# Will this change to a Trainium2 kernel pass its check?

The kernel runs 3 model parts in a row (beit, qwen317, starcoder3) on the 8 cores of one Trainium2 chip. It is written with Tile and Bass and kept as a source tree under src/, which a build step joins into one file. The check builds it, runs it in the instruction-level simulator with the race detector on, and compares the outputs with a reference. The source before the change passes.

## The change

~~~diff
--- a/src/beit/ln1.py
+++ b/src/beit/ln1.py
@@ -6,7 +6,7 @@
 SEMS = ("l_z", "l_st", "l_hn", "l_tr", "l_ev", "l_qk", "l_v", "l_qe", "l_ve")
 def dve(k):
     nc, s = k.nc.vector, k.sem
-    x, h, bn, mv, rs = k.sb("b_x"), k.sb("b_h"), k.sb("b_bn"), k.sb("b_mv"), k.sb("b_rs")
+    x, bn, mv = k.sb("b_x"), k.sb("b_bn"), k.sb("b_mv")
     for i in range(TILES + 4):
         if i < TILES:
             stream.landed(k, nc, load.X[i])
@@ -14,14 +14,11 @@
                 nc.bn_stats(out=bn[:, i, c, :], in_=x[:, i, c * 512 : (c + 1) * 512]).then_inc(s["l_st"], 1)
             nc.wait_ge(s["l_st"], 2 * i + 2)
             nc.bn_aggr(out=mv[:, i, :], in_=bn[:, i, :, :]).then_inc(s["stat"], 1)
-        if 1 <= i <= TILES:
-            n = i - 1
-            nc.wait_ge(s["root"], ROOT_LN1 + n + 1)
-            nc.reciprocal(rs[:, n : n + 1], rs[:, n : n + 1]).then_inc(s["flip"], 1)
-            nc.wait_ge(s["flip"], ROOT_LN1 + n + 1)
-            nc.tensor_scalar(h[:, n, :], x[:, n, :], mv[:, n, 0:1], rs[:, n : n + 1], SUB, MUL).then_inc(s["l_hn"], 1)
         if i == 0:
             fold.first_dve(k)
+            normalize(k, 0)
+        if 2 <= i <= TILES:
+            normalize(k, i - 1)
         if i == 3:
             fold.bias_dve(k)
         if i == 4:
@@ -35,6 +32,12 @@
             if n == 0:
                 nc.wait_ge(s["w_d"], 5)
             nc.tensor_tensor(k.sb("b_v")[:, n, :], k.bank(6 + n % 2)[:, 0:128], k.sb("b_bvb")[:], ADD).then_inc(s["l_ve"], 1)
+def normalize(k, n):
+    nc, s, rs = k.nc.vector, k.sem, k.sb("b_rs")[:, n : n + 1]
+    nc.wait_ge(s["root"], ROOT_LN1 + n + 1)
+    nc.reciprocal(rs, rs).then_inc(s["flip"], 1)
+    nc.wait_ge(s["flip"], ROOT_LN1 + n + 1)
+    nc.tensor_scalar(k.sb("b_h")[:, n, :], k.sb("b_x")[:, n, :], k.sb("b_mv")[:, n, 0:1], rs, SUB, MUL).then_inc(s["l_hn"], 1)
 def zeros_dve(k):
     for head in range(2):
         other = slice(64 - head * 64, 128 - head * 64)
@@ -45,7 +48,7 @@
         if i < TILES:
             nc.wait_ge(s["stat"], STAT_LN1 + i + 1)
             nc.activation(k.sb("b_rs")[:, i : i + 1], k.sb("b_mv")[:, i, 1:2], ACT.Sqrt, bias=k.sb("eps6")[:]).then_inc(s["root"], 1)
-        if i == 1:
+        if i == 0:
             fold.scale_act(k)
         if 2 <= i <= TILES + 1:
             n = i - 2
--- a/src/main.py
+++ b/src/main.py
@@ -45,7 +45,7 @@
         k.y1_all = nc.dram_tensor("y1_all", [256, 2048], BF)
         k.y2_all = nc.dram_tensor("y2_all", [256, 3072], BF)
         k.sem = sems.take(tc, LOCAL, REMOTE)
-        used = [n for n in plan.tensors if n not in second.FIRST_USED]
+        used = [n for n in plan.tensors if n not in (*second.FIRST_USED, *third.FIRST_USED)]
         end1, end2, end3 = (k.sem[f"end{n}"] for n in (1, 2, 3))
         with tc.tile_critical(name="attention", done={(end1, 1): k.memory(used), (end1, 2): [k.y0_all[:, :]]}):
             first.sp(k)
@@ -53,20 +53,19 @@
             first.act(k)
             first.dve(k)
             first.pool(k)
-        nc.sync.dma_start(out=outs[0][:, :], in_=k.y0_all[:, :])
-        with tc.tile_critical(name="hidden", done={(end2, 1): k.memory(second.USED), (end2, 2): [k.y1_all[:, :], k.y2_all[:, :]]}):
+        with tc.tile_critical(name="hidden", done={(end2, 1): k.memory(second.USED), (end2, 2): [k.y1_all[:, :]]}):
             second.sp(k)
             second.pe(k)
             second.act(k)
             second.dve(k)
             second.pool(k)
         nc.sync.dma_start(out=outs[1][:, :], in_=k.y1_all[:, :])
-        nc.sync.dma_start(out=outs[2][0:128, :], in_=k.y2_all[0:128, :])
+        nc.sync.dma_start(out=outs[0][:, :], in_=k.y0_all[:, :])
         with tc.tile_critical(name="last", done={(end3, 1): [*k.memory(third.USED), k.y2_all[:, :]]}):
             third.sp(k)
             third.pe(k)
             third.act(k)
             third.dve(k)
             third.pool(k)
-        nc.sync.dma_start(out=outs[2][128:256, :], in_=k.y2_all[128:256, :])
+        nc.sync.dma_start(out=outs[2][:, :], in_=k.y2_all[:, :])
 
--- a/src/qwen/load.py
+++ b/src/qwen/load.py
@@ -7,7 +7,7 @@
 END = WDOWN + 6
 SEMS = ("q_small_in",)
 def loads(k):
-    mixed, normed, handed = (("a_in", 80),), (("h_in3", 16),), (("y_in1", 16),)
+    mixed, normed, handed = (("a_in", 80),), (("h_in3", 16),), (("y_in1", 16), ("ss_in1", 16))
     gate_up = (mixed, mixed, normed, normed, handed, handed)
     out = []
     for name, lo, n in (("q", 0, 256), ("k", 256, 128), ("v", 384, 128)):
--- a/src/sections/first.py
+++ b/src/sections/first.py
@@ -23,20 +23,16 @@
         b_mlp.down_pe(k, a)
         if a in (2, 3):
             b_tail.reduce_pe(k, a - 2)
+        if a in (3, 4):
+            b_tail.square_pe(k, a - 3)
     q_qkv.pe(k, 0, 0, 16)
-    for a in (0, 1):
-        b_tail.square_pe(k, a)
     for a in (2, 3, 4):
         b_tail.reduce_pe(k, a)
-    for a in (0, 1):
-        b_tail.rows_pe(k, a)
     q_qkv.pe(k, 1, 0, 8)
     q_attn.turn_pe(k, 0)
     q_qkv.pe(k, 1, 8, 12)
     q_attn.scores_pe(k, 0)
     q_qkv.pe(k, 1, 12, 16)
-    for a in (2, 3, 4):
-        b_tail.rows_pe(k, a)
     q_attn.weights_pe(k, 0)
     q_attn.mix_pe(k, 0)
     q_oproj.pe(k, 0)
@@ -45,6 +41,8 @@
     q_attn.weights_pe(k, 1)
     q_attn.mix_pe(k, 1)
     q_oproj.pe(k, 1)
+    for a in range(5):
+        b_tail.rows_pe(k, a)
     for a in (0, 1):
         q_oproj.sum_pe(k, a)
         q_oproj.square_pe(k, a)
@@ -59,25 +57,23 @@
         b_mlp.down_act(k, a)
         if a in (2, 3):
             b_tail.square_act(k, a - 2)
+        if a in (3, 4):
+            b_tail.square_out(k, a - 3)
     q_qkv.order_act(k, 0)
     q_qkv.order_act(k, 1)
-    for a in (0, 1):
-        b_tail.square_out(k, a)
     q_qkv.root_act(k, 0)
     q_qkv.root_act(k, 1)
     q_qkv.empty_act(k, 0)
-    for a in (0, 1):
-        b_tail.rows_act(k, a)
     q_attn.soft_act(k, 0)
     q_qkv.empty_act(k, 1)
-    for a in (2, 3, 4):
-        b_tail.rows_act(k, a)
     q_attn.mix_act(k, 0)
     q_oproj.empty_act(k, 0)
     q_attn.soft_act(k, 1)
     q_attn.mix_act(k, 1)
     k.warm("Sqrt", 2)
     q_oproj.empty_act(k, 1)
+    for a in range(5):
+        b_tail.rows_act(k, a)
     for a in (0, 1):
         q_oproj.rows_act(k, a)
 def dve(k):
@@ -125,16 +121,14 @@
         b_mlp.down_pool(k, a)
         if a in (2, 3):
             b_tail.early_pool(k, a - 2)
-    for a in (0, 1):
-        b_tail.square_pool(k, a)
+        if a in (3, 4):
+            b_tail.square_pool(k, a - 3)
     q_qkv.value_pool(k, 0)
-    for a in (0, 1):
-        b_tail.rows_pool(k, a)
     q_qkv.value_pool(k, 1)
-    for a in (2, 3, 4):
-        b_tail.rows_pool(k, a)
     for a in (0, 1):
         q_oproj.empty_pool(k, a)
+    for a in range(5):
+        b_tail.rows_pool(k, a)
     for a in (0, 1):
         q_oproj.norm_pool(k, a)
 def sp(k):
--- a/src/sections/second.py
+++ b/src/sections/second.py
@@ -6,8 +6,8 @@
 from src.star import mlp as s_mlp
 from src.star import norm as s_norm
 Q, S = q_mlp.M, s_mlp.M
-FIRST_USED = ("q_recv", "q_y1T", "q_y1", "m_hid", "m_silu", "s_mom", "s_t", "s_h", "s_h_all", "s_wup", "s_wdown", "s_bd", "s_res", "s_part", "s_recv", "s_y2")
-USED = (*FIRST_USED, "ident", "pick", "spread", "ones32", "twos32", "eps5", "eps6", "warm", "vecs2", "q_h2_all", "q_wgu", "q_wdown", "q_part", "q_x1T",
+FIRST_USED = ("q_recv", "q_y1T", "q_y1", "m_hid", "m_silu", "s_mom", "s_t", "s_h", "s_h_all", "s_wup", "s_wdown", "s_bd", "s_res", "s_part", "s_recv")
+USED = (*FIRST_USED, "ident", "pick", "ones32", "twos32", "eps5", "eps6", "warm", "vecs2", "q_h2_all", "q_wgu", "q_wdown", "q_part", "q_x1T",
         "r_sq", "r_g", "r_tok", "r_rs")
 def pe(k):
     for u in (0, 1, 2):
@@ -27,10 +27,6 @@
     s_norm.total_pe(k, 1)
     mlp.down_pe(k, S, 0)
     s_norm.rows_pe(k, 1)
-    s_mlp.up_pe(k, 3)
-    s_mlp.up_pe(k, 4)
-    s_mlp.sum_pe(k, 0)
-    s_mlp.up_pe(k, 5)
 def act(k):
     k.warm("Silu", 3)
     for u in (0, 1, 2):
@@ -53,8 +49,6 @@
     k.warm("Gelu_apprx_tanh", 5)
     mlp.down_act(k, S, 0)
     s_norm.rows_act(k, 1)
-    for u in (3, 4, 5):
-        s_mlp.up_act(k, u)
 def dve(k):
     for u in (0, 1, 2):
         q_mlp.up_dve(k, u)
@@ -70,7 +64,6 @@
     s_norm.moments_dve(k, 1)
     s_norm.norm_dve(k, 1)
     mlp.down_dve(k, S, 0)
-    s_mlp.rows_dve(k, 0)
 def pool(k):
     mlp.down_pool(k, Q, 0)
     s_norm.norm_pool(k, 0)
@@ -81,14 +74,13 @@
     mlp.down_pool(k, S, 0)
     s_norm.rows_pool(k, 1)
     s_mlp.bias_pool(k, 1)
-    s_mlp.rows_pool(k, 0)
 def sp(k):
     sp = k.nc.sync
     stream.issue(k, s_load.loads(k), BEIT_END + q_load.END - q_load.WQKV)
-    for name, count in (("m_h", 12), ("z_y", 1), ("z_b", 6)):
+    for name, count in (("m_ed", 7), ("m_ea", 7), ("f_p", 6)):
         sp.wait_ge(k.sem[name], count)
     sp.nop().then_inc(k.sem["end2"], 1)
-    for name, count in (("y1_in", 64), ("y2_in0", 48)):
+    for name, count in (("y1_in", 64),):
         sp.wait_ge(k.sem[name], count)
     sp.nop().then_inc(k.sem["end2"], 1)
 
--- a/src/sections/third.py
+++ b/src/sections/third.py
@@ -1,22 +1,32 @@
 from src.common import exchange, mlp
 from src.star import mlp as s_mlp
 S = s_mlp.M
-USED = ("spread", "m_hid", "s_wdown", "s_part", "s_recv", "s_res", "s_y2")
+FIRST_USED = ("s_y2",)
+USED = ("spread", "vecs2", "m_hid", "s_h_all", "s_wup", "s_wdown", "s_part", "s_recv", "s_res", "s_y2")
 SENDS = {"a_sent": 5, "h_sent": 4, "d_sent": 5, "y_sent": 4, "p_sent": 6, "sent": 19}
 def pe(k):
+    s_mlp.up_pe(k, 3)
+    s_mlp.up_pe(k, 4)
+    s_mlp.sum_pe(k, 0)
+    s_mlp.up_pe(k, 5)
     mlp.down_pe(k, S, 1)
     s_mlp.sum_pe(k, 1)
 def act(k):
+    for u in (3, 4, 5):
+        s_mlp.up_act(k, u)
     mlp.down_act(k, S, 1)
 def dve(k):
+    s_mlp.rows_dve(k, 0)
     mlp.down_dve(k, S, 1)
     s_mlp.rows_dve(k, 1)
 def pool(k):
+    s_mlp.rows_pool(k, 0)
     mlp.down_pool(k, S, 1)
     s_mlp.rows_pool(k, 1)
 def sp(k):
     sp = k.nc.sync
-    sp.wait_ge(k.sem["y2_in1"], 48)
+    for a in range(2):
+        sp.wait_ge(k.sem[f"y2_in{a}"], 48)
     for name, n in SENDS.items():
         sp.wait_ge(k.sem[name], n * exchange.SENT)
     sp.nop().then_inc(k.sem["end3"], 1)
--- a/src/star/load.py
+++ b/src/star/load.py
@@ -15,8 +15,9 @@
     for n in range(3):
         out.append((k.sb("s_bd")[:, n, :], bias[n].unsqueeze(1).to_broadcast([8, 16, 128]), None))
     down = rows(k, "starcoder3_w_down")
+    windows = (("m_u", 4), ("p_in0", 16)), (("m_u", 6), ("h3_in0", 16)), (("p_in1", 16),)
     for m in range(2 * CHUNKS):
-        out.append((k.sb("s_wdown")[:, m, :], down[:, m, :], (("m_u", 4), ("p_in0", 16)) if m < 2 else (("m_u", 6), ("h3_in0", 16))))
+        out.append((k.sb("s_wdown")[:, m, :], down[:, m, :], windows[m // 2]))
     assert len(out) == END - WUP
     return out
 
~~~

## Review

The change reorders work in ln1.py, first.py, second.py, third.py, both load.py files and main.py. The order of each engine in the first section is needed. Which calls stand before and after the moved tail calls in first.py on PE and ACT?

~~~text
$ cat -n src/sections/first.py | sed -n '1,80p'
1	from src.beit import attn as b_attn
2	from src.beit import fold as b_fold
3	from src.beit import ln1 as b_ln1
4	from src.beit import load as b_load
5	from src.beit import mlp as b_mlp
6	from src.beit import oproj as b_oproj
7	from src.beit import tail as b_tail
8	from src.common import clock, consts, counts, stream
9	from src.qwen import attn as q_attn
10	from src.qwen import load as q_load
11	from src.qwen import oproj as q_oproj
12	from src.qwen import qkv as q_qkv
13	def pe(k):
14	    k.nc.tensor.wait_ge(k.sem["c_pool"], 4)
15	    clock.spin(k, 3, 6)
16	    consts.pe(k, 0)
17	    clock.spin(k, 3, 3)
18	    b_ln1.pe(k)
19	    b_attn.pe(k)
20	    b_oproj.pe(k)
21	    b_mlp.up_pe(k)
22	    for a in range(5):
23	        b_mlp.down_pe(k, a)
24	        if a in (2, 3):
25	            b_tail.reduce_pe(k, a - 2)
26	    q_qkv.pe(k, 0, 0, 16)
27	    for a in (0, 1):
28	        b_tail.square_pe(k, a)
29	    for a in (2, 3, 4):
30	        b_tail.reduce_pe(k, a)
31	    for a in (0, 1):
32	        b_tail.rows_pe(k, a)
33	    q_qkv.pe(k, 1, 0, 8)
34	    q_attn.turn_pe(k, 0)
35	    q_qkv.pe(k, 1, 8, 12)
36	    q_attn.scores_pe(k, 0)
37	    q_qkv.pe(k, 1, 12, 16)
38	    for a in (2, 3, 4):
39	        b_tail.rows_pe(k, a)
40	    q_attn.weights_pe(k, 0)
41	    q_attn.mix_pe(k, 0)
42	    q_oproj.pe(k, 0)
43	    q_attn.turn_pe(k, 1)
44	    q_attn.scores_pe(k, 1)
45	    q_attn.weights_pe(k, 1)
46	    q_attn.mix_pe(k, 1)
47	    q_oproj.pe(k, 1)
48	    for a in (0, 1):
49	        q_oproj.sum_pe(k, a)
50	        q_oproj.square_pe(k, a)
51	def act(k):
52	    b_load.gains(k, k.nc.scalar)
53	    consts.loads(k, k.nc.scalar, 0)
54	    b_ln1.act(k)
55	    b_attn.act(k)
56	    b_oproj.act(k)
57	    b_mlp.up_act(k)
58	    for a in range(5):
59	        b_mlp.down_act(k, a)
60	        if a in (2, 3):
61	            b_tail.square_act(k, a - 2)
62	    q_qkv.order_act(k, 0)
63	    q_qkv.order_act(k, 1)
64	    for a in (0, 1):
65	        b_tail.square_out(k, a)
66	    q_qkv.root_act(k, 0)
67	    q_qkv.root_act(k, 1)
68	    q_qkv.empty_act(k, 0)
69	    for a in (0, 1):
70	        b_tail.rows_act(k, a)
71	    q_attn.soft_act(k, 0)
72	    q_qkv.empty_act(k, 1)
73	    for a in (2, 3, 4):
74	        b_tail.rows_act(k, a)
75	    q_attn.mix_act(k, 0)
76	    q_oproj.empty_act(k, 0)
77	    q_attn.soft_act(k, 1)
78	    q_attn.mix_act(k, 1)
79	    k.warm("Sqrt", 2)
80	    q_oproj.empty_act(k, 1)
~~~

first.py lines 22-50 show tail PE calls interleaved with q_qkv and q_attn. Which calls follow on DVE, Pool and SP, and which counts close the first section?

~~~text
$ cat -n src/sections/first.py | sed -n '80,152p'
80	    q_oproj.empty_act(k, 1)
81	    for a in (0, 1):
82	        q_oproj.rows_act(k, a)
83	def dve(k):
84	    consts.dve(k)
85	    b_ln1.zeros_dve(k)
86	    b_ln1.dve(k)
87	    consts.dve_late(k)
88	    b_load.small_dve(k)
89	    b_attn.dve(k)
90	    b_oproj.dve(k)
91	    for a in range(5):
92	        b_mlp.down_dve(k, a)
93	        if a in (2, 3):
94	            b_tail.reduce_dve(k, a - 2)
95	            b_tail.gain_dve(k, a - 2)
96	    q_qkv.order_dve(k, 0)
97	    q_qkv.order_dve(k, 1)
98	    q_qkv.root_dve(k, 0)
99	    q_qkv.root_dve(k, 1)
100	    q_qkv.rotate_dve(k, 0)
101	    for a in (2, 3, 4):
102	        b_tail.reduce_dve(k, a)
103	    q_attn.turn_dve(k, 0)
104	    q_attn.soft_dve(k, 0)
105	    q_qkv.rotate_dve(k, 1)
106	    q_attn.norm_dve(k, 0)
107	    q_attn.weights_dve(k, 0)
108	    q_attn.turn_dve(k, 1)
109	    q_attn.soft_dve(k, 1)
110	    q_oproj.empty_dve(k, 0)
111	    q_attn.norm_dve(k, 1)
112	    q_attn.weights_dve(k, 1)
113	    q_oproj.empty_dve(k, 1)
114	    for a in (0, 1):
115	        q_oproj.rows_dve(k, a)
116	        q_oproj.norm_dve(k, a)
117	def pool(k):
118	    consts.pool(k)
119	    b_fold.scale_pool(k)
120	    b_oproj.residual_pool(k)
121	    b_attn.pool(k)
122	    b_oproj.pool(k)
123	    q_load.tables_pool(k)
124	    for a in range(5):
125	        b_mlp.down_pool(k, a)
126	        if a in (2, 3):
127	            b_tail.early_pool(k, a - 2)
128	    for a in (0, 1):
129	        b_tail.square_pool(k, a)
130	    q_qkv.value_pool(k, 0)
131	    for a in (0, 1):
132	        b_tail.rows_pool(k, a)
133	    q_qkv.value_pool(k, 1)
134	    for a in (2, 3, 4):
135	        b_tail.rows_pool(k, a)
136	    for a in (0, 1):
137	        q_oproj.empty_pool(k, a)
138	    for a in (0, 1):
139	        q_oproj.norm_pool(k, a)
140	def sp(k):
141	    stream.issue(k, b_load.first_loads(k), 0)
142	    consts.loads(k, k.nc.sync, 1)
143	    consts.loads(k, k.nc.sync, 2)
144	    stream.issue(k, b_load.loads(k, k.nc.sync.partition_id()), b_load.SMALL)
145	    q_load.small_sp(k)
146	    stream.issue(k, q_load.loads(k), b_load.END)
147	    for name, count in (("x_p", 4), ("root", counts.ROOT_QMLP + 2), ("x_d", 6), ("h2_in0", 16)):
148	        k.nc.sync.wait_ge(k.sem[name], count)
149	    k.nc.sync.nop().then_inc(k.sem["end1"], 1)
150	    for name, count in (("y0_in0", 32), ("y0_in1", 48)):
151	        k.nc.sync.wait_ge(k.sem[name], count)
152	    k.nc.sync.nop().then_inc(k.sem["end1"], 1)
~~~

Lines 83-139 give the DVE and Pool orders, and SP closes on x_p, root, x_d, h2_in0 and y0_in0, y0_in1. In tail.py, which banks, tiles and semaphores do reduce, square and rows use?

~~~text
$ cat -n src/beit/tail.py | sed -n '1,69p'
1	from src.beit.config import EARLY, FT, ORDER, TILES
2	from src.common import exchange, rows
3	from src.common.consts import column
4	from src.common.kit import ACT, ADD, MUL
5	SEMS = ("t_p", "t_d", "t_a", "t_g", "y_sent")
6	SUM = (1, 2, 5, 6, 7)
7	REMOTE = ("y_in0", "y_in1", "ss_in0", "ss_in1", "y0_in0", "y0_in1")
8	LAND = (16, 16, 16, 32, 48)
9	def reduce_pe(k, a):
10	    nc, s = k.nc.tensor, k.sem
11	    nc.wait_ge(s[f"d_in{min(a, EARLY)}"], LAND[a] if a < EARLY else LAND[TILES - 1])
12	    if a == 2:
13	        nc.wait_ge(s["d_ea"], TILES)
14	    for j in range(FT):
15	        mm = nc.matmul(bank(k, a)[:, j * 16 : (j + 1) * 16], k.sb("b_recv")[:, a, j * 128 : (j + 1) * 128], k.sb("pick")[:, 0:16], start=True, stop=True)
16	    mm.then_inc(s["t_p"], 1)
17	def bank(k, a):
18	    return k.bank((0, 1, 3, 4, 5)[a])
19	def reduce_dve(k, a):
20	    nc, s, tmp = k.nc.vector, k.sem, k.sb("b_ytmp")[:, a % 2, :, :]
21	    nc.wait_ge(s["t_p"], SUM[a])
22	    if a >= 2:
23	        nc.wait_ge(s["t_d"], 2 * a - 2)
24	    scale = k.sb("b_lsmT")[:].unsqueeze(2).to_broadcast([128, FT, 16])
25	    nc.tensor_tensor(tmp, bank(k, a)[:, 0:128].rearrange("p (j q) -> p j q", q=16), scale, MUL).then_inc(s["t_d"], 1)
26	    nc.wait_ge(s["t_d"], 2 * a + 1)
27	    nc.tensor_tensor(k.sb("b_y0T")[:, a, :], tmp.rearrange("p j q -> p (j q)"), k.sb("b_xbT")[:, a, :, :].rearrange("p j q -> p (j q)"), ADD).then_inc(s["t_d"], 1)
28	def square_act(k, a):
29	    nc, s = k.nc.scalar, k.sem
30	    nc.wait_ge(s["t_d"], 2 * a + 2)
31	    nc.activation(k.sb("b_ysq")[:, a, :], k.sb("b_y0T")[:, a, :], ACT.Square).then_inc(s["t_a"], 1)
32	def square_pe(k, a):
33	    nc, s = k.nc.tensor, k.sem
34	    nc.wait_ge(s["t_a"], a + 1)
35	    for j in range(FT):
36	        mm = nc.matmul(k.bank(6 + a)[0:16, 0:1], k.sb("b_ysq")[:, a, j * 16 : (j + 1) * 16], k.sb("ones")[:, 0:1], start=j == 0, stop=j == FT - 1)
37	    mm.then_inc(s["t_p"], 1)
38	def square_out(k, a):
39	    nc, s = k.nc.scalar, k.sem
40	    nc.wait_ge(s["t_p"], a + 3)
41	    nc.activation(k.sb("q_ss")[:, a : a + 1], k.bank(6 + a)[0:16, 0:1], ACT.Copy).then_inc(s["t_a"], 1)
42	def gain_dve(k, a):
43	    nc, s = k.nc.vector, k.sem
44	    nc.wait_ge(s["t_d"], 2 * a + 2)
45	    out = k.sb("b_hg")[:, a, :].rearrange("p (n c) -> p n c", n=2)
46	    for n in range(2):
47	        op = nc.tensor_tensor(rows.tiles(out[:, n, :]), rows.tiles(k.sb("b_y0T")[:, a, :]), rows.each_token(column(k, "qwen317_g_a", 8 * n, 8), 8), MUL)
48	    op.then_inc(s["t_g"], 1)
49	def early_pool(k, a):
50	    k.nc.gpsimd.wait_ge(k.sem["t_g"], a + 1)
51	    exchange.spread(k, k.sb("q_h_all")[:, a, :, :], k.sb("b_hg")[:, a, :], "R p t -> S p R t", f"y_in{a}", "y_sent")
52	def square_pool(k, a):
53	    k.nc.gpsimd.wait_ge(k.sem["t_a"], a + 3)
54	    exchange.spread(k, k.sb("q_ss_all")[:, a : a + 1], k.sb("q_ss")[:, a : a + 1], "R q c -> S (R q) c", f"ss_in{a}", "y_sent")
55	def rows_pe(k, a):
56	    nc, s = k.nc.tensor, k.sem
57	    nc.wait_ge(s["t_d"], 2 * a + 2)
58	    nc.wait_ge(s["t_a"], min(a, 1) + 3)
59	    if a >= 2:
60	        nc.wait_ge(s["t_a"], a + 3)
61	    nc.transpose(k.bank_bf(6 + a % 2)[:, 0:128], k.sb("b_y0T")[:, a, :], k.sb("ident")[:]).then_inc(s["t_p"], 1)
62	def rows_act(k, a):
63	    nc, s = k.nc.scalar, k.sem
64	    nc.wait_ge(s["t_p"], a + 8)
65	    nc.activation(k.sb("b_y0")[:, a, :], k.bank_bf(6 + a % 2)[:, 0:128], ACT.Copy).then_inc(s["t_a"], 1)
66	def rows_pool(k, a):
67	    k.nc.gpsimd.wait_ge(k.sem["t_a"], a + 5)
68	    out = k.y0_all[ORDER[a] * 128 : ORDER[a] * 128 + 128, :]
69	    exchange.spread(k, out, k.sb("b_y0")[:, a, :], "R (j q) f -> S (R q) (j f)", f"y0_in{int(a >= EARLY)}", "sent", q=16)
~~~

tail.py lines 32-41 put square_pe in banks 6 and 7, and lines 61-65 put rows_pe in the same two; increments of t_p and t_a stay in one order. The hazards are banks 6 and 7 shared with BEiT down or Qwen, lost waits on them, and counts. Which banks does down_pe use?

~~~text
$ cat -n src/beit/mlp.py | sed -n '1,62p'
1	from src.beit import load
2	from src.beit.config import FT, MT, TILES
3	from src.beit.oproj import PIECE, RESIDUAL
4	from src.common import clock, exchange, stream
5	from src.common.consts import column
6	from src.common.kit import ACT
7	SEMS = ("u_m", "u_g", "d_o", "d_ed", "d_ea", "d_sent")
8	REMOTE = ("d_in0", "d_in1", "d_in2")
9	LOW = 3
10	PAIR = (0, 2, 4, 6, 2)
11	def up_pe(k):
12	    nc, s, h2T = k.nc.tensor, k.sem, k.sb("b_h2T_all")
13	    clock.spin(k, 3, 10)
14	    stream.landed(k, nc, load.WUP)
15	    for p in range(FT // PIECE):
16	        nc.wait_ge(s[f"h_in{p}"], exchange.LANDED)
17	        if p == 0:
18	            nc.wait_ge(s["o_d"], RESIDUAL + 2 * TILES)
19	            nc.wait_ge(s["o_a"], 2 + FT // 2)
20	        for m in range(MT):
21	            for j in range(p * PIECE, (p + 1) * PIECE):
22	                for n, (a0, a1) in enumerate(((0, LOW), (LOW, TILES))):
23	                    rhs = h2T[:, :, j, a0 * 16 : a1 * 16].rearrange("p r (a q) -> p a r q", q=16)
24	                    mm = nc.matmul(k.bank(2 * m + n)[:, 0 : (a1 - a0) * 128], k.sb("b_wup")[:, j, m * 128 : (m + 1) * 128], rhs, start=j == 0, stop=j == FT - 1)
25	            if p == FT // PIECE - 1:
26	                mm.then_inc(s["u_m"], 1)
27	def up_act(k):
28	    nc, s = k.nc.scalar, k.sem
29	    for m in range(MT):
30	        nc.wait_ge(s["u_m"], m + 1)
31	        for n, (a0, a1) in enumerate(((0, LOW), (LOW, TILES))):
32	            nc.activation(k.sb("b_hidT")[:, m, a0 * 128 : a1 * 128], k.bank(2 * m + n)[:, 0 : (a1 - a0) * 128], ACT.Gelu_apprx_tanh,
33	                          bias=column(k, "beit_b_up", m)).then_inc(s["u_g"], 1)
34	def down_pe(k, a):
35	    nc, s = k.nc.tensor, k.sem
36	    if a == 0:
37	        stream.landed(k, nc, load.WDOWN)
38	    if a == TILES - 1:
39	        nc.wait_ge(s["d_ed"], 2)
40	        nc.wait_ge(s["d_ea"], 2)
41	    for n in range(2):
42	        for m in range(MT):
43	            if a == 0 and n == 0:
44	                nc.wait_ge(s["u_g"], 2 * (m + 1))
45	            mm = nc.matmul(k.bank(PAIR[a] + n), k.sb("b_hidT")[:, m, a * 128 : (a + 1) * 128], k.sb("b_wdown")[:, m, n * 512 : (n + 1) * 512], start=m == 0, stop=m == MT - 1)
46	        mm.then_inc(s["d_o"], 1)
47	def down_dve(k, a):
48	    nc, s = k.nc.vector, k.sem
49	    if a == 0:
50	        nc.wait_ge(s["a_sent"], exchange.SENT * TILES)
51	    nc.wait_ge(s["d_o"], 2 * a + 1)
52	    nc.tensor_copy(k.sb("b_part")[:, a, 0:512], k.bank(PAIR[a])).then_inc(s["d_ed"], 1)
53	def down_act(k, a):
54	    nc, s = k.nc.scalar, k.sem
55	    if a == 0:
56	        nc.wait_ge(s["a_sent"], exchange.SENT * TILES)
57	    nc.wait_ge(s["d_o"], 2 * a + 2)
58	    nc.activation(k.sb("b_part")[:, a, 512:1024], k.bank(PAIR[a] + 1), ACT.Copy).then_inc(s["d_ea"], 1)
59	def down_pool(k, a):
60	    k.nc.gpsimd.wait_ge(k.sem["d_ed"], a + 1)
61	    k.nc.gpsimd.wait_ge(k.sem["d_ea"], a + 1)
62	    exchange.scatter(k, k.sb("b_recv")[:, a, :], k.sb("b_part")[:, a, :], "R (S q) f -> S (R q) f", f"d_in{min(a, 2)}", "d_sent")
~~~

mlp.py line 10 puts down_pe of tile 3 in banks 6 and 7, drained by DVE and ACT at lines 52 and 58; square_pe(0) now enters bank 6 on t_a of 1 alone. On the Qwen side, q_oproj.pe(1) now stands just before the moved rows_pe. Which banks does qwen/oproj.py write there, which engines drain them, and what waits guard them?

~~~text
$ cat -n src/qwen/oproj.py | sed -n '1,74p'
1	from src.common import exchange, rows, stream
2	from src.common.consts import column
3	from src.common.counts import ROOT_QMLP, STAT_QMLP
4	from src.common.kit import ACT, ADD, FREE, MUL
5	from src.qwen import load
6	from src.qwen.config import D, FT
7	SEMS = ("x_o", "x_ed", "x_ea", "x_p", "x_d", "x_sq")
8	REMOTE = ("o_in0", "o_in1", "h2_in0", "h2_in1")
9	def pe(k, a):
10	    nc, s = k.nc.tensor, k.sem
11	    if a == 0:
12	        stream.landed(k, nc, load.WO)
13	    nc.wait_ge(s["q_me"], a + 1)
14	    if a:
15	        nc.wait_ge(s["x_ed"], 2)
16	        nc.wait_ge(s["x_ea"], 2)
17	    for c in range(4):
18	        for g in range(2):
19	            mm = nc.matmul(k.bank(4 + c), k.sb("q_mixT")[:, a, g, :], k.sb("q_wo")[:, g, c * 512 : (c + 1) * 512], start=g == 0, stop=g == 1)
20	        mm.then_inc(s["x_o"], 1)
21	def empty_dve(k, a):
22	    if a == 0:
23	        k.nc.vector.wait_ge(k.sem["h_sent"], 4 * exchange.SENT)
24	    for c in (0, 2):
25	        k.nc.vector.wait_ge(k.sem["x_o"], 4 * a + c + 1)
26	        k.nc.vector.tensor_copy(k.sb("q_part")[:, a, c * 512 : (c + 1) * 512], k.bank(4 + c)).then_inc(k.sem["x_ed"], 1)
27	def empty_act(k, a):
28	    if a == 0:
29	        k.nc.scalar.wait_ge(k.sem["h_sent"], 4 * exchange.SENT)
30	    for c in (1, 3):
31	        k.nc.scalar.wait_ge(k.sem["x_o"], 4 * a + c + 1)
32	        k.nc.scalar.activation(k.sb("q_part")[:, a, c * 512 : (c + 1) * 512], k.bank(4 + c), ACT.Copy).then_inc(k.sem["x_ea"], 1)
33	def empty_pool(k, a):
34	    nc, s = k.nc.gpsimd, k.sem
35	    nc.wait_ge(s["x_ed"], 2 * a + 2)
36	    nc.wait_ge(s["x_ea"], 2 * a + 2)
37	    exchange.scatter(k, k.sb("q_recv_o")[:, a, :], k.sb("q_part")[:, a, :], "R (S q) c -> S (R q) c", f"o_in{a}", "p_sent")
38	def sum_pe(k, a):
39	    nc, s = k.nc.tensor, k.sem
40	    nc.wait_ge(s[f"o_in{a}"], exchange.LANDED)
41	    if a == 0:
42	        nc.wait_ge(s["q_ex"], 4)
43	    else:
44	        nc.wait_ge(s["root"], ROOT_QMLP + 1)
45	    rows.add_up(k, k.bank(3), k.sb("q_recv_o")[:, a, :], FT).then_inc(s["x_p"], 1)
46	def square_pe(k, a):
47	    nc, s = k.nc.tensor, k.sem
48	    nc.wait_ge(s["stat"], STAT_QMLP + a + 1)
49	    nc.matmul(k.bank(3)[:, 256:272], k.sb("ones32")[:].to_broadcast([128, 128]), k.sb("r_tok")[:, a, 0:16], start=True, stop=True).then_inc(s["x_p"], 1)
50	def rows_dve(k, a):
51	    nc, s, x1 = k.nc.vector, k.sem, k.sb("q_x1T")[:, a, :]
52	    nc.wait_ge(s["x_p"], 2 * a + 1)
53	    y0 = k.sb("b_y0T")[:, a, :].unsqueeze(1).to_broadcast([128, 2, 128])
54	    nc.tensor_tensor(x1.rearrange("p (n c) -> p n c", n=2), k.bank(3)[:, 0:256].rearrange("p (n c) -> p n c", n=2), y0, ADD).then_inc(s["x_d"], 1)
55	    nc.wait_ge(s["x_d"], 3 * a + 1)
56	    gain = rows.each_token(column(k, "qwen317_g_m", 0, FT), FT)
57	    nc.tensor_tensor(rows.tiles(k.sb("r_g")[:, a, 0:256]), rows.tiles(x1), gain, MUL).then_inc(s["x_d"], 1)
58	    nc.wait_ge(s["x_sq"], a + 1)
59	    nc.tensor_reduce(k.sb("r_tok")[:, a, 0:16], rows.by_token(k.sb("r_sq")[:, a, :]), axis=FREE, op=ADD).then_inc(s["stat"], 1)
60	def rows_act(k, a):
61	    nc, s = k.nc.scalar, k.sem
62	    nc.wait_ge(s["x_d"], 3 * a + 1)
63	    nc.activation(k.sb("r_sq")[:, a, :], k.sb("q_x1T")[:, a, :], ACT.Square).then_inc(s["x_sq"], 1)
64	    nc.wait_ge(s["x_p"], 2 * a + 2)
65	    nc.activation(k.sb("r_rs")[:, a, :], k.bank(3)[:, 256:272], ACT.Sqrt, bias=k.sb("eps6")[:], scale=1.0 / D).then_inc(s["root"], 1)
66	def norm_dve(k, a):
67	    nc, s, rs = k.nc.vector, k.sem, k.sb("r_rs")[:, a, :]
68	    nc.wait_ge(s["root"], ROOT_QMLP + a + 1)
69	    nc.reciprocal(rs, rs).then_inc(s["flip"], 1)
70	    nc.wait_ge(s["flip"], ROOT_QMLP + a + 1)
71	    nc.tensor_tensor(rows.tiles(k.sb("q_h2T")[:, a, :]), rows.tiles(k.sb("r_g")[:, a, 0:256]), rows.each_tile(rs, FT), MUL).then_inc(s["x_d"], 1)
72	def norm_pool(k, a):
73	    k.nc.gpsimd.wait_ge(k.sem["x_d"], 3 * a + 3)
74	    exchange.spread(k, k.sb("q_h2_all")[:, a, :, :], k.sb("q_h2T")[:, a, :], "R p c -> S p R c", f"h2_in{a}", "sent")
~~~

qwen/oproj.py lines 24-26 have DVE drain bank 6 and lines 30-32 have ACT drain bank 7, counted in x_ed and x_ea; rows_pe in tail.py waits on neither. How does kit.py turn a bank index into memory, and does sb or warm add waits?

~~~text
$ cat -n src/common/kit.py | sed -n '1,23p'
1	from concourse import mybir
2	BF = mybir.dt.bfloat16
3	F32 = mybir.dt.float32
4	ADD, SUB, MUL = mybir.AluOpType.add, mybir.AluOpType.subtract, mybir.AluOpType.mult
5	POW, MAX = mybir.AluOpType.pow, mybir.AluOpType.max
6	FREE = mybir.AxisListType.X
7	ACT = mybir.ActivationFunctionType
8	CORES = 8
9	GROUP = [list(range(CORES))]
10	class Kit:
11	    def __init__(self, tc, ins, outs, arena):
12	        self.tc, self.nc, self.ins, self.outs, self.arena = tc, tc.nc, ins, outs, arena
13	        self.sem = {}
14	    def sb(self, name):
15	        return self.arena.tensors[name]
16	    def memory(self, names):
17	        return [*(self.sb(name)[:] for name in names), self.arena.psum[:]]
18	    def bank(self, b, n=1):
19	        return self.arena.psum[:, b * 512 : (b + n) * 512]
20	    def bank_bf(self, b, n=1):
21	        return self.bank(b, n).bitcast(BF)
22	    def warm(self, name, n):
23	        self.nc.scalar.activation(self.sb("warm")[:, n : n + 1], self.sb("eps6")[:], getattr(ACT, name))
~~~

kit.py lines 18-19 map bank b to columns b*512 of one PSUM tensor, so banks are the same bytes for every user; sb adds no wait. That keeps banks 6 and 7 open as races. A cycle of waits would also fail the check, so which waits does ln1.py hold around normalize?

~~~text
$ cat -n src/beit/ln1.py | sed -n '1,76p'
1	from src.beit import fold, load
2	from src.beit.config import FT, TILES
3	from src.common import clock, consts, stream
4	from src.common.counts import ROOT_LN1, STAT_LN1
5	from src.common.kit import ACT, ADD, MUL, SUB
6	SEMS = ("l_z", "l_st", "l_hn", "l_tr", "l_ev", "l_qk", "l_v", "l_qe", "l_ve")
7	def dve(k):
8	    nc, s = k.nc.vector, k.sem
9	    x, h, bn, mv, rs = k.sb("b_x"), k.sb("b_h"), k.sb("b_bn"), k.sb("b_mv"), k.sb("b_rs")
10	    for i in range(TILES + 4):
11	        if i < TILES:
12	            stream.landed(k, nc, load.X[i])
13	            for c in range(2):
14	                nc.bn_stats(out=bn[:, i, c, :], in_=x[:, i, c * 512 : (c + 1) * 512]).then_inc(s["l_st"], 1)
15	            nc.wait_ge(s["l_st"], 2 * i + 2)
16	            nc.bn_aggr(out=mv[:, i, :], in_=bn[:, i, :, :]).then_inc(s["stat"], 1)
17	        if 1 <= i <= TILES:
18	            n = i - 1
19	            nc.wait_ge(s["root"], ROOT_LN1 + n + 1)
20	            nc.reciprocal(rs[:, n : n + 1], rs[:, n : n + 1]).then_inc(s["flip"], 1)
21	            nc.wait_ge(s["flip"], ROOT_LN1 + n + 1)
22	            nc.tensor_scalar(h[:, n, :], x[:, n, :], mv[:, n, 0:1], rs[:, n : n + 1], SUB, MUL).then_inc(s["l_hn"], 1)
23	        if i == 0:
24	            fold.first_dve(k)
25	        if i == 3:
26	            fold.bias_dve(k)
27	        if i == 4:
28	            fold.value_dve(k)
29	        if i == TILES + 3:
30	            consts.vecs_dve(k, 1)
31	            consts.vecs_dve(k, 2)
32	        if i >= 4:
33	            n = i - 4
34	            nc.wait_ge(s["l_v"], n + 1)
35	            if n == 0:
36	                nc.wait_ge(s["w_d"], 5)
37	            nc.tensor_tensor(k.sb("b_v")[:, n, :], k.bank(6 + n % 2)[:, 0:128], k.sb("b_bvb")[:], ADD).then_inc(s["l_ve"], 1)
38	def zeros_dve(k):
39	    for head in range(2):
40	        other = slice(64 - head * 64, 128 - head * 64)
41	        k.nc.vector.memset(k.sb("b_qT")[other, head, :], 0.0).then_inc(k.sem["l_z"], 1)
42	def act(k):
43	    nc, s, hT = k.nc.scalar, k.sem, k.sb("b_hT")
44	    for i in range(TILES + 3):
45	        if i < TILES:
46	            nc.wait_ge(s["stat"], STAT_LN1 + i + 1)
47	            nc.activation(k.sb("b_rs")[:, i : i + 1], k.sb("b_mv")[:, i, 1:2], ACT.Sqrt, bias=k.sb("eps6")[:]).then_inc(s["root"], 1)
48	        if i == 1:
49	            fold.scale_act(k)
50	        if 2 <= i <= TILES + 1:
51	            n = i - 2
52	            nc.wait_ge(s["l_tr"], n + 1)
53	            nc.activation(hT[:, :, n * 128 : (n + 1) * 128], k.bank_bf(n % 2).rearrange("p (j t) -> p j t", j=FT), ACT.Copy).then_inc(s["l_ev"], 1)
54	        if i >= 3:
55	            n = i - 3
56	            ps, at = k.bank(4 + n % 2), slice(n * 128, (n + 1) * 128)
57	            nc.wait_ge(s["l_qk"], 2 * n + 2)
58	            if n == 0:
59	                nc.wait_ge(s["w_d"], 3)
60	            for head in range(2):
61	                own = slice(head * 64, head * 64 + 64)
62	                nc.activation(k.sb("b_qT")[own, head, at], ps[own, 0:128], ACT.Identity, bias=k.sb("b_q8")[own], scale=0.125).then_inc(s["l_qe"], 1)
63	            nc.activation(k.sb("b_kT")[:, at], ps[:, 128:256], ACT.Identity, bias=k.sb("b_kb")[:]).then_inc(s["l_qe"], 1)
64	def pe(k):
65	    nc, s, h, hT, w = k.nc.tensor, k.sem, k.sb("b_h"), k.sb("b_hT"), k.sb("b_wf")
66	    for i in range(TILES + 1):
67	        if i < TILES:
68	            nc.wait_ge(s["l_hn"], i + 1)
69	            if i >= 2:
70	                nc.wait_ge(s["l_ev"], i - 1)
71	            for j in range(FT):
72	                t = nc.transpose(k.bank_bf(i % 2)[:, j * 128 : (j + 1) * 128], h[:, i, j::FT], k.sb("ident")[:])
73	            t.then_inc(s["l_tr"], 1)
74	        if i == 0:
75	            fold.bias_pe(k)
76	            clock.spin(k, 7, 4)
~~~

ln1.py lines 17-24 show that normalize(0) moved from i of 1 to just after first_dve at i of 0, and line 48 moves scale_act ahead by one tile. Do fold.py's first_dve and scale_act wait on later instructions of the other engine?

~~~text
$ cat -n src/beit/fold.py | sed -n '1,54p'
1	from src.beit import load
2	from src.beit.config import FT
3	from src.common import consts, stream
4	from src.common.consts import VECS, column
5	from src.common.kit import ACT, ADD, F32, MUL
6	SEMS = ("w_pool", "w_act", "w_b", "w_d")
7	ON_ACT = (1, 3, 5, 7)
8	def ready(k, engine, n=3):
9	    for m in range(n):
10	        stream.landed(k, engine, load.WQKV + m)
11	def scale_pool(k):
12	    nc, s = k.nc.gpsimd, k.sem
13	    nc.wait_ge(s["w_d"], 1)
14	    ready(k, nc)
15	    for j in range(FT):
16	        if j not in ON_ACT:
17	            nc.tensor_scalar(k.sb("b_wf")[:, :, j, :], k.sb("b_wqkv")[:, :, j, :], k.sb("b_g32")[:, j : j + 1], 0.0, MUL, ADD).then_inc(s["w_pool"], 1)
18	def scale_act(k):
19	    nc, s = k.nc.scalar, k.sem
20	    nc.wait_ge(s["w_d"], 1)
21	    ready(k, nc)
22	    for j in ON_ACT:
23	        nc.activation(k.sb("b_wf")[:, :, j, :], k.sb("b_wqkv")[:, :, j, :], ACT.Copy, scale=k.sb("b_g32")[:, j : j + 1]).then_inc(s["w_act"], 1)
24	def bias_pe(k):
25	    nc, s, w, b = k.nc.tensor, k.sem, k.sb("b_wqkv"), k.sb("b_gb")[:, 1, :]
26	    nc.wait_ge(s["w_d"], 1)
27	    ready(k, nc)
28	    for n in range(2):
29	        for j in range(FT):
30	            mm = nc.matmul(k.bank(3)[:, n : n + 1], w[:, n, j, :], b[:, j : j + 1], start=j == 0, stop=j == FT - 1)
31	    mm.then_inc(s["w_b"], 1)
32	    for j in range(FT):
33	        mm = nc.matmul(k.bank(3)[0:1, 128:256], b[:, j : j + 1], w[:, 2, j, :], start=j == 0, stop=j == FT - 1)
34	    mm.then_inc(s["w_b"], 1)
35	    nc.wait_ge(s["w_d"], 4)
36	    nc.matmul(k.bank(2)[:, 0:128], k.sb("b_one")[0:1, :], k.sb("b_vrow")[0:1, :], start=True, stop=True).then_inc(s["w_b"], 1)
37	def first_dve(k):
38	    nc, s = k.nc.vector, k.sem
39	    nc.wait_ge(s["b_ga"], 32)
40	    nc.memset(k.sb("b_one")[0:1, :], 1.0)
41	    nc.tensor_copy(k.sb("b_g32")[:], k.sb("b_gb")[:, 0, :]).then_inc(s["w_d"], 1)
42	def bias_dve(k):
43	    nc, s = k.nc.vector, k.sem
44	    nc.wait_ge(s["w_b"], 2)
45	    consts.vecs_dve(k, 0)
46	    nc.wait_ge(s["c_d"], VECS[0])
47	    nc.tensor_scalar(k.sb("b_q8")[:], k.bank(3)[:, 0:1], column(k, "beit_b_q", 0), 0.125, ADD, MUL).then_inc(s["w_d"], 1)
48	    nc.tensor_scalar(k.sb("b_kb")[:], k.bank(3)[:, 1:2], column(k, "beit_b_k", 0), 0.0, ADD, ADD).then_inc(s["w_d"], 1)
49	    nc.tensor_copy(k.sb("b_vrow")[0:1, :], k.bank(3)[0:1, 128:256]).then_inc(s["w_d"], 1)
50	def value_dve(k):
51	    nc, s = k.nc.vector, k.sem
52	    nc.wait_ge(s["w_b"], 3)
53	    stream.landed(k, nc, load.BV)
54	    nc.tensor_tensor(k.sb("b_bvb")[:], k.bank(2)[:, 0:128], k.sb("b_bv")[:], ADD).then_inc(s["w_d"], 1)
~~~

fold.py lines 18-21 and 37-41 wait on w_d of 1, b_ga of 32 and landed loads; first_dve precedes normalize(0), so no mutual wait appears between DVE and ACT. Do the loads that scale_act needs carry windows in beit/load.py that wait on later work?

~~~text
$ cat -n src/beit/load.py | sed -n '1,41p'
1	import concourse.bass as bass
2	from src.beit.config import ORDER, SLOT, TILES
3	from src.common.consts import VECS, column
4	from src.common.kit import ADD, MUL
5	WQKV, BV, SMALL, TOEP, WO, WUP, WDOWN, END = 1, 8, 9, 16, 17, 19, 20, 21
6	X = (0, 4, 5, 6, 7)
7	SEMS = ("b_pre", "b_ga")
8	def first_loads(k):
9	    x, wq = k.ins["beit_x"], k.sb("b_wqkv")
10	    tiles = [(k.sb("b_x")[:, i, :], x[i * 128 : (i + 1) * 128, :], None) for i in range(TILES)]
11	    weights = [(wq[:, n, :, :], by_eight(k.ins[f"beit_w_{name}"][:, :]), None) for n, name in enumerate(("q", "k", "v"))]
12	    out = tiles[:1] + weights + tiles[1:]
13	    out.append((k.sb("b_bv")[:], k.ins["beit_b_v"][:].partition_broadcast(128), None))
14	    assert len(out) == SMALL
15	    return out
16	def loads(k, pid):
17	    x = k.ins["beit_x"]
18	    out = [(k.sb(name)[:], k.ins[src][:].partition_broadcast(80), None) for name, src in (("b_bo", "beit_b_o"), ("b_lsa", "beit_ls_a"))]
19	    for i in ORDER:
20	        a = SLOT[i]
21	        out.append((k.sb("b_xown")[a * 16 : (a + 1) * 16, :], x[bass.ds(pid * 16 + i * 128, 16), :], None))
22	    bias = k.ins["beit_pos_bias"]
23	    out.append((k.sb("b_toep")[:], bass.AP(bias[:, :].tensor, 0, [[1, 128], [1279, 2], [1, 1152]]), None))
24	    wo = rows(k, "beit_w_o")
25	    out += [(k.sb("b_wo")[:, j : j + 4, :], wo[:, j : j + 4, :], None) for j in (0, 4)]
26	    out.append((k.sb("b_wup")[:], rows(k, "beit_w_up"), None))
27	    out.append((k.sb("b_wdown")[:], rows(k, "beit_w_down"), (("l_qe", 3 * TILES), ("l_ve", TILES))))
28	    assert len(out) == END - SMALL
29	    return out
30	def by_eight(w):
31	    return w.rearrange("(p j) c -> p j c", j=8)
32	def gains(k, engine):
33	    for n, name in enumerate(("beit_g_a", "beit_b_a")):
34	        engine.dma_start(out=k.sb("b_gb")[:, n, :], in_=k.ins[name][:].rearrange("(p j) -> p j", j=8)).then_inc(k.sem["b_ga"], 16)
35	def rows(k, name):
36	    return k.ins[name][:, :].rearrange("(j p) c -> p j c", p=128)
37	def small_dve(k):
38	    nc, s = k.nc.vector, k.sem["b_pre"]
39	    nc.wait_ge(k.sem["c_d"], VECS[1])
40	    nc.tensor_copy(k.sb("b_lsmT")[:], column(k, "beit_ls_m", 0, 8)).then_inc(s, 1)
41	    nc.tensor_tensor(k.sb("b_bdl")[:], column(k, "beit_b_down", 0, 8), column(k, "beit_ls_m", 0, 8), MUL).then_inc(s, 1)
~~~

beit/load.py does not tie the early loads to scale_act. The counts that drain banks 6 and 7 could still be waited on by PE elsewhere. Which lines in src wait on d_ed, d_ea, x_ed or x_ea?

~~~text
$ grep -rnE '"(d_ed|d_ea|x_ed|x_ea)"' src
src/qwen/oproj.py:7:SEMS = ("x_o", "x_ed", "x_ea", "x_p", "x_d", "x_sq")
src/qwen/oproj.py:15:        nc.wait_ge(s["x_ed"], 2)
src/qwen/oproj.py:16:        nc.wait_ge(s["x_ea"], 2)
src/qwen/oproj.py:26:        k.nc.vector.tensor_copy(k.sb("q_part")[:, a, c * 512 : (c + 1) * 512], k.bank(4 + c)).then_inc(k.sem["x_ed"], 1)
src/qwen/oproj.py:32:        k.nc.scalar.activation(k.sb("q_part")[:, a, c * 512 : (c + 1) * 512], k.bank(4 + c), ACT.Copy).then_inc(k.sem["x_ea"], 1)
src/qwen/oproj.py:35:    nc.wait_ge(s["x_ed"], 2 * a + 2)
src/qwen/oproj.py:36:    nc.wait_ge(s["x_ea"], 2 * a + 2)
src/beit/tail.py:13:        nc.wait_ge(s["d_ea"], TILES)
src/beit/mlp.py:7:SEMS = ("u_m", "u_g", "d_o", "d_ed", "d_ea", "d_sent")
src/beit/mlp.py:39:        nc.wait_ge(s["d_ed"], 2)
src/beit/mlp.py:40:        nc.wait_ge(s["d_ea"], 2)
src/beit/mlp.py:52:    nc.tensor_copy(k.sb("b_part")[:, a, 0:512], k.bank(PAIR[a])).then_inc(s["d_ed"], 1)
src/beit/mlp.py:58:    nc.activation(k.sb("b_part")[:, a, 512:1024], k.bank(PAIR[a] + 1), ACT.Copy).then_inc(s["d_ea"], 1)
src/beit/mlp.py:60:    k.nc.gpsimd.wait_ge(k.sem["d_ed"], a + 1)
src/beit/mlp.py:61:    k.nc.gpsimd.wait_ge(k.sem["d_ea"], a + 1)
~~~

The grep over src lists the waits on d_ed, d_ea, x_ed and x_ea: neither square_pe nor rows_pe has one. PE waits in q_attn also stand near the moved calls. What do the Qwen attention calls of tile 1 wait on before q_oproj.pe(1)?

~~~text
$ cat -n src/qwen/attn.py | sed -n '8,84p'
8	    nc.wait_ge(s["q_rot"], 7 * a + 7)
9	    if a:
10	        nc.wait_ge(s["q_td"], 1)
11	    for h in range(3):
12	        t = nc.transpose(k.bank_bf(2)[:, h * 128 : (h + 1) * 128], k.sb("q_qk")[:, a, h, :], k.sb("ident")[:])
13	    t.then_inc(s["q_t"], 1)
14	def scores_pe(k, a):
15	    nc, s, qkT = k.nc.tensor, k.sem, k.sb("q_qkT")
16	    nc.wait_ge(s["q_td"], 2 * a + 1)
17	    if a:
18	        nc.wait_ge(s["q_ex"], 2 * a)
19	    for g in range(2):
20	        ps = k.bank(3)[:, g * 256 : g * 256 + 128 * (a + 1)]
21	        if a:
22	            nc.matmul(ps[:, 0:128], qkT[:, a, g, :], qkT[:, 0, 2, :], start=True, stop=True)
23	        diag = ps[:, a * 128 : (a + 1) * 128]
24	        nc.matmul(diag, k.sb("ident")[:], k.sb("mask")[:], start=True, stop=False)
25	        mm = nc.matmul(diag, qkT[:, a, g, :], qkT[:, a, 2, :], start=False, stop=True)
26	    mm.then_inc(s["q_s"], 1)
27	def weights_pe(k, a):
28	    nc, s = k.nc.tensor, k.sem
29	    nc.wait_ge(s["q_nd"], 3 * a + 3)
30	    if a:
31	        nc.wait_ge(s["q_pe"], a)
32	    for g in range(2):
33	        for c in range(a + 1):
34	            at = (g * (a + 1) + c) * 128
35	            t = nc.transpose(k.bank_bf(4)[:, at : at + 128], k.sb("q_p")[:, a, g, c * 128 : (c + 1) * 128], k.sb("ident")[:])
36	    t.then_inc(s["q_pt"], 1)
37	def mix_pe(k, a):
38	    nc, s = k.nc.tensor, k.sem
39	    nc.wait_ge(s["q_pe"], a + 1)
40	    nc.wait_ge(s["q_v"], a + 1)
41	    if a:
42	        nc.wait_ge(s["q_me"], a)
43	    for g in range(2):
44	        for c in range(a + 1):
45	            mm = nc.matmul(k.bank(5)[:, g * 128 : (g + 1) * 128], k.sb("q_v")[:, c, :], k.sb("q_pT")[:, a, g * (a + 1) + c, :], start=c == 0, stop=c == a)
46	    mm.then_inc(s["q_mm"], 1)
47	def turn_dve(k, a):
48	    nc, s = k.nc.vector, k.sem
49	    nc.wait_ge(s["q_t"], a + 1)
50	    nc.tensor_copy(k.sb("q_qkT")[:, a, :, :], k.bank_bf(2)[:, 0:384].rearrange("p (h t) -> p h t", h=3)).then_inc(s["q_td"], 1)
51	    small = k.sb("q_small")
52	    nc.tensor_scalar(small[:, FS + 2 * a : FS + 2 * a + 2], small[:, FR + 4 * a : FR + 4 * a + 2], SCALE, 0.0, MUL, ADD).then_inc(s["q_td"], 1)
53	def soft_dve(k, a):
54	    nc, s, small = k.nc.vector, k.sem, k.sb("q_small")
55	    mx = small[:, MX + 2 * a : MX + 2 * a + 2]
56	    nc.wait_ge(s["q_s"], a + 1)
57	    nc.tensor_reduce(mx, k.bank(3)[:, 0:512].rearrange("p (g r) -> p g r", g=2)[:, :, 0 : 128 * (a + 1)], axis=FREE, op=MAX, negate=True).then_inc(s["q_sd"], 1)
58	    nc.wait_ge(s["q_sd"], 2 * a + 1)
59	    nc.wait_ge(s["q_td"], 2 * a + 2)
60	    nc.tensor_tensor(mx, mx, small[:, FS + 2 * a : FS + 2 * a + 2], MUL).then_inc(s["q_sd"], 1)
61	def soft_act(k, a):
62	    nc, s, small = k.nc.scalar, k.sem, k.sb("q_small")
63	    nc.wait_ge(s["q_sd"], 2 * a + 2)
64	    for g in range(2):
65	        n = 2 * a + g
66	        nc.activation(k.sb("q_p")[:, a, g, 0 : 128 * (a + 1)], k.bank(3)[:, g * 256 : g * 256 + 128 * (a + 1)], ACT.Exp, bias=small[:, MX + n : MX + n + 1],
67	                      scale=small[:, FS + n : FS + n + 1], accum_out=small[:, SUM + n : SUM + n + 1]).then_inc(s["q_ex"], 1)
68	def norm_dve(k, a):
69	    nc, s, small = k.nc.vector, k.sem, k.sb("q_small")
70	    tot = small[:, SUM + 2 * a : SUM + 2 * a + 2]
71	    nc.wait_ge(s["q_ex"], 2 * a + 2)
72	    nc.reciprocal(tot, tot).then_inc(s["q_nd"], 1)
73	    nc.wait_ge(s["q_nd"], 3 * a + 1)
74	    for g in range(2):
75	        p = k.sb("q_p")[:, a, g, 0 : 128 * (a + 1)]
76	        nc.tensor_scalar(p, p, tot[:, g : g + 1], 0.0, MUL, ADD).then_inc(s["q_nd"], 1)
77	def weights_dve(k, a):
78	    nc, s, n = k.nc.vector, k.sem, 2 * (a + 1)
79	    nc.wait_ge(s["q_pt"], a + 1)
80	    nc.tensor_copy(k.sb("q_pT")[:, a, 0:n, :], k.bank_bf(4)[:, 0 : n * 128].rearrange("p (n t) -> p n t", n=n)).then_inc(s["q_pe"], 1)
81	def mix_act(k, a):
82	    nc, s = k.nc.scalar, k.sem
83	    nc.wait_ge(s["q_mm"], a + 1)
84	    nc.activation(k.sb("q_mixT")[:, a, :, :], k.bank(5)[:, 0:256].rearrange("p (g t) -> p g t", g=2), ACT.Copy).then_inc(s["q_me"], 1)
~~~

qwen/attn.py gives PE no wait on a later drain, so the accesses to banks 6 and 7 stay unordered.

## Verdict

1. The change moves square_pe(0) ahead of down_pe(4) and rows_pe behind q_oproj.pe(1). kit.py 18-19 make a bank index the same PSUM bytes for every user.
2. rows_pe(0) and rows_pe(1) write banks 6 and 7 (tail.py 61). q_oproj.pe(1) has just filled them; DVE drains 6 and ACT drains 7 (qwen/oproj.py 24-32). rows_pe waits on t_d and t_a of the earlier tail; x_ed and x_ea reach PE at lines 15-16, before tile 1 is written. Before, rows preceded q_oproj.pe(0), and q_me covered it through ACT order. This should fire.
3. square_pe(0) writes bank 6 after t_a of 1, from square_act(0), which needs reduce_dve(0). down_dve(3) reads bank 6 later on DVE (mlp.py 10, 52). d_in1 concerns tile 1. This should fire too. square_pe(1) is covered: square_act(1) follows down_act(3).
4. Counts: t_p and t_a keep their sequence.
5. Layer norm: first_dve precedes normalize(0), Sqrt precedes scale_act; no cycle.
6. Tile's treatment of the done lists was not read; a refusal stays open but is unlikely. The unordered PSUM accesses weigh most.

Forecast: data race.

## The check

~~~text
tile_stack_beit_qwen317_starcoder3.py: 36 modules, 1634 lines
E   concourse.bass_interp.WorkerRaceCondition: Worker process crashed during simulation: 2 (exit code 1), 3 (exit code 1), 5 (exit code 1), 7 (exit code 1), 8 (exit code 1)
E   Worker 2 raised bass_rust.PsumBankConflict: PSUM bank conflict (core 1): PE WRITE(psum_all) and the earlier DVE READ(psum_all) both use PSUM bank 6, partitions 0-31, and nothing orders them: the earlier instruction is DVE instruction #119 and engine PE is only synchronized with DVE instructions through #116. Two engines may not access one 2048-byte PSUM bank within the same 32-partition quadrant at the same time, reads included and whether or not their bytes overlap (here partitions 0-127 on DVE and 0-15 on PE): the bank is one single-ported RAM per partition and the hardware does not arbitrate. On trn2 the NEFF runs to completion and NRT reports TRAINIUM_NC_ERROR_TYPE_PSUM_COLLISION (NRT_EXEC_COMPLETED_WITH_ERR, code 1004), a colliding read can return corrupted data and a colliding Activation or DVE write is mostly dropped; measured for every pairing of a PE write, an Activation read or write and a DVE read or write in one block, clean across quadrants and across banks. Order the two with a semaphore wait, or put them on different banks. (neuron-cc's scheduler fences such pairs,
E   Prior Instruction I-1628 : DVE TensorCopy wait:S[d_o]>=7 out=[dt.bfloat16@timed_kernel/b_part_136_set+3072:[[5120, 128], [1, 512]]] in=[dt.float32@psum_all_set+3072:[[4096, 128], [1, 512]]]  update:S[d_ed]++1 layer=timed_kernel
E   Current Instruction I-965 :  PE Matmult wait:S[t_a]>=1 out=[dt.float32@psum_all_set+3072:[[4096, 16], [1, 1]]] in=[dt.bfloat16@timed_kernel/ones_100_set:[[128, 128], [1, 1]], dt.bfloat16@timed_kernel/b_ysq_160_set:[[256, 128], [1, 16]]] start_tensor_calc=True stop_tensor_calc=False tile_size=(128, 32) tile_position=(0, 0)  layer=timed_kernel
E   Prior READ AP: PhysicalAccessPattern(ap=[[4096, 128], [1, 512]], offset=3072, dtype=dt.float32, dynamic_ap_info=None, memref='psum_all', memsetref='psum_all_set', shape_register=None, bass_ap=None)
E   Current WRITE AP: PhysicalAccessPattern(ap=[[4096, 16], [1, 1]], offset=3072, dtype=dt.float32, dynamic_ap_info=None, memref='psum_all', memsetref='psum_all_set', shape_register=None, bass_ap=None)
E   Prior Instruction Traceback:
E     File "test_sim_stack_beit_qwen317_starcoder3.py", line 1161, in test_tile_stack_beit_qwen317_starcoder3
E       _rtest()
E     File "test_sim_stack_beit_qwen317_starcoder3.py", line 867, in test_tile_stack_beit_qwen317_starcoder3
E       _ret = tile_stack_beit_qwen317_starcoder3_kernel(tc, ins, outs)
E     File "src/main.py:54, in tile_stack_beit_qwen317_starcoder3_kernel
E       sections_first__dve(k)
E     File "src/sections/first.py:88, in sections_first__dve
E       beit_mlp__down_dve(k, a)
E     File "src/beit/mlp.py:52, in beit_mlp__down_dve
E       nc.tensor_copy(k.sb("b_part")[:, a, 0:512], k.bank(beit_mlp__PAIR[a])).then_inc(s["d_ed"], 1)
E   Current Instruction Traceback:
E     File "test_sim_stack_beit_qwen317_starcoder3.py", line 1161, in test_tile_stack_beit_qwen317_starcoder3
E       _rtest()
E     File "test_sim_stack_beit_qwen317_starcoder3.py", line 867, in test_tile_stack_beit_qwen317_starcoder3
E       _ret = tile_stack_beit_qwen317_starcoder3_kernel(tc, ins, outs)
E     File "src/main.py:52, in tile_stack_beit_qwen317_starcoder3_kernel
E       sections_first__pe(k)
E     File "src/sections/first.py:27, in sections_first__pe
E       beit_tail__square_pe(k, a - 3)
E     File "src/beit/tail.py:36, in beit_tail__square_pe
E       mm = nc.matmul(k.bank(6 + a)[0:16, 0:1], k.sb("b_ysq")[:, a, j * 16 : (j + 1) * 16], k.sb("ones")[:, 0:1], start=j == 0, stop=j == beit_config__FT - 1)
E   (The other workers' errors are in this exception's `raised`, and on stderr.)
1 failed
~~~

## Finding the cause

The check did report bank 6: the matmul of square_pe(0) against the DVE copy of down_dve(3). It stopped there, so the lines did not show rows_pe on banks 6 and 7 behind q_oproj. With a wait on each missing drain, does the kernel pass?

The message names PE's matmul at tail.py line 36, waiting on t_a of 1, against DVE's copy of bank 6 at mlp.py line 52, waiting on d_o of 7. PAIR puts down tile 3 in banks 6 and 7. The first.py lines that move square_pe(a - 3) into the down loop let square_pe(0) follow down_pe(3), while t_a of 1 reaches back to reduce_dve(0), before down_dve(3). The same omission lies where rows_pe now follows q_oproj.pe(1): banks 6 and 7 then hold output chunks 2 and 3, which DVE counts in x_ed up to 4 and ACT in x_ea up to 4, and rows_pe waits on neither. square_pe(1) is covered, since square_act(1) follows down_act(3) on ACT.

~~~diff
--- a/src/beit/tail.py
+++ b/src/beit/tail.py
@@ -32,6 +32,8 @@
 def square_pe(k, a):
     nc, s = k.nc.tensor, k.sem
     nc.wait_ge(s["t_a"], a + 1)
+    if a == 0:
+        nc.wait_ge(s["d_ed"], TILES - 1)
     for j in range(FT):
         mm = nc.matmul(k.bank(6 + a)[0:16, 0:1], k.sb("b_ysq")[:, a, j * 16 : (j + 1) * 16], k.sb("ones")[:, 0:1], start=j == 0, stop=j == FT - 1)
     mm.then_inc(s["t_p"], 1)
@@ -56,6 +58,8 @@
     nc, s = k.nc.tensor, k.sem
     nc.wait_ge(s["t_d"], 2 * a + 2)
     nc.wait_ge(s["t_a"], min(a, 1) + 3)
+    if a < 2:
+        nc.wait_ge(s["x_ea" if a else "x_ed"], 4)
     if a >= 2:
         nc.wait_ge(s["t_a"], a + 3)
     nc.transpose(k.bank_bf(6 + a % 2)[:, 0:128], k.sb("b_y0T")[:, a, :], k.sb("ident")[:]).then_inc(s["t_p"], 1)
~~~

The kernel likely passes: square_pe(0) waits for the fourth d_ed, and rows_pe of tiles 0 and 1 waits for the fourth x_ed and x_ea. Each of these drains comes from DVE or ACT work that needs no later PE instruction, so no cycle should arise.

~~~text
tile_stack_beit_qwen317_starcoder3.py: 36 modules, 1638 lines
Relative error of output 0 in the simulator: 3.366e-03
Relative error of output 1 in the simulator: 4.791e-03
Relative error of output 2 in the simulator: 5.373e-03
1 passed
~~~

The fix was run again with one part left out at a time (lines of the changed kernel):
- src/beit/tail.py:35: needed; without it: E   concourse.bass_interp.WorkerRaceCondition: Worker process crashed during simulation: 2 (exit code 1), 3 (exit code 1), 6 (exit code 1)
- src/beit/tail.py:59: needed; without it: E   concourse.bass_interp.WorkerRaceCondition: Worker process crashed during simulation: 1 (exit code 1), 2 (exit code 1), 3 (exit code 1), 4 (exit code 1), 5 (exit code 1), 6 (exit code 1), 7 (exit c

## Why

In the changed src/sections/first.py, square_pe(0) follows down_pe(3), whose results occupy banks 6 and 7. Its wait on t_a of 1 does not cover the DVE copy of bank 6 in down_dve(3), and the first run raised PsumBankConflict on these two instructions. The moved rows_pe likewise follows q_oproj.pe(1), which refills banks 6 and 7; DVE and ACT drain them under x_ed and x_ea. With waits on d_ed, x_ed and x_ea in src/beit/tail.py the kernel passed; without either part WorkerRaceCondition came back. The x_ed and x_ea waits were left out together and the printed line names no bank, so bank 6 and bank 7 are not isolated. In these runs, PE's reuse of a bank failed where nothing ordered the earlier drain before it, and held where such an order existed, directly or through other engines.

Read before the verdict: src/sections/first.py:1-80, src/sections/first.py:80-152, src/beit/tail.py:1-69, src/beit/mlp.py:1-62, src/qwen/oproj.py:1-74, src/common/kit.py:1-23, src/beit/ln1.py:1-76, src/beit/fold.py:1-54, src/beit/load.py:1-41, src/qwen/attn.py:8-84.
